# Will this change to a Trainium2 kernel pass its check?

The kernel runs 3 model parts in a row (electra, cnx2, lstm) on the 8 cores of one Trainium2 chip. It is written with Tile and Bass and kept as a source tree under src/, which a build step joins into one file. The check builds it, runs it in the instruction-level simulator with the race detector on, and compares the outputs with a reference. The source before the change passes.

## The change

~~~diff
--- a/src/cnx2/config.py
+++ b/src/cnx2/config.py
@@ -5,5 +5,6 @@
 MAIN, HALO, TAPS = 48, 3, 7
 WINDOW = MAIN + 2 * HALO
 EPS = 1e-6
+HALVES = (slice(0, 3), slice(3, 6))
 WIDTHS = (WINDOW, MAIN)
 
--- a/src/cnx2/conv.py
+++ b/src/cnx2/conv.py
@@ -1,17 +1,24 @@
-from src.common.kit import F32, P
+from src.common.kit import BF, F32, P
 from src.common.norms import row_norm
 from src.common.turns import turn
-from src.cnx2.config import DIM, EPS, KD, MAIN, TAPS
-from src.common.kit import BF
-def run(kit, work, psum, ex, b):
-    nc = kit.nc
-    taken, diag, out = kit.tile(f"taken{b}"), kit.tile(f"diag{b}"), kit.tile(f"h_out{b}")
-    ps = psum.tile([P, 1024], F32, name="conv_ps", tag="two")
-    for a in range(KD):
-        for j in range(TAPS):
-            nc.tensor.matmul(ps[0:MAIN, a * P : (a + 1) * P], lhsT=taken[a][:, j : j + MAIN], rhs=diag[:, a, j, :], start=j == 0, stop=j == TAPS - 1)
+from src.cnx2.config import DIM, EPS, HALVES, KD, MAIN, TAPS
+class Conv:
+    def __init__(self, kit, psum, b):
+        self.kit, self.b = kit, b
+        self.ps = psum.tile([P, 1024], F32, name="conv_ps", tag="two")
+    def run(self, half):
+        taken, diag = self.kit.tile(f"taken{self.b}"), self.kit.tile(f"diag{self.b}")
+        for a in range(half.start, half.stop):
+            for j in range(TAPS):
+                out = self.ps[0:MAIN, a * P : (a + 1) * P]
+                self.kit.nc.tensor.matmul(out, lhsT=taken[a][:, j : j + MAIN], rhs=diag[:, a, j, :], start=j == 0, stop=j == TAPS - 1)
+def send(kit, work, psum, ex, b, conv):
+    nc, out = kit.nc, kit.tile(f"h_out{b}")
     h = work.tile([MAIN, DIM], BF, name="c_h")
-    row_norm(kit, work, h[:], ps[0:MAIN, 0:DIM], kit.tile(f"c_g_a{b}")[:], kit.tile(f"c_b_a{b}")[:], EPS, DIM // 2)
-    nc.vector.tensor_copy(out[:], turn(kit, psum, h[:], KD))
-    ex.gather((kit.h_in[:], out[:], "R p a t -> S p R a t"))
+    row_norm(kit, work, h[:], conv.ps[0:MAIN, 0:DIM], kit.tile(f"c_g_a{b}")[:], kit.tile(f"c_b_a{b}")[:], EPS, DIM // 2)
+    for i, half in enumerate(HALVES):
+        ps = turn(kit, psum, h[:, half.start * P : half.stop * P], KD // 2)
+        copy = nc.scalar.copy if i else nc.vector.tensor_copy
+        copy(out[:, half, :], ps)
+        ex.gather((kit.h_in[:, :, half, :], out[:, half, :], "R p a t -> S p R a t"))
 
--- a/src/cnx2/down.py
+++ b/src/cnx2/down.py
@@ -1,6 +1,6 @@
 from src.common.kit import ALU, F32, P
 from src.cnx2 import grn
-from src.cnx2.config import HALO, KD, KH, MAIN, ROWS, WIDTHS, WINDOW
+from src.cnx2.config import HALO, HALVES, KD, KH, MAIN, ROWS, WIDTHS, WINDOW
 def product(kit, psum, b, hid, a, tag):
     ps = psum.tile([P, 512], F32, name=f"c_down_{tag}", tag=tag)
     for k in range(KH):
@@ -12,7 +12,7 @@
     out = kit.tile(f"y_out{b}")
     kit.nc.gpsimd.memset(out[:, 0, :, 0:HALO], 0.0)
     kit.nc.gpsimd.memset(out[:, 7, :, WINDOW - HALO :], 0.0)
-def partial(kit, work, psum, ex, b):
+def partial(kit, work, psum, ex, b, meanwhile=None):
     nc, plain, out = kit.nc, kit.plain, kit.tile(f"y_out{b}")
     lo = (WIDTHS[b] - MAIN) // 2
     size = grn.sizes(kit, work, b)
@@ -22,28 +22,33 @@
         nc.scalar.copy(plain[:, a, :], product(kit, psum, b, kit.tile(f"hid{b}"), a, "one"))
         if a == 1:
             grn.send(kit, psum, ex, b, size)
-    for a in range(KD):
-        ps = product(kit, psum, b, kit.tile(f"scaled{b}"), a, "one")
-        if a == 0:
-            inverse = grn.inverse(kit, work, psum, b)
-        by_core = lambda x: x.rearrange("p (s t) -> p s t", t=MAIN)
-        nc.vector.scalar_tensor_tensor(out[:, :, a, lo : lo + MAIN], by_core(ps), inverse[:], by_core(plain[:, a, :]), ALU.mult, ALU.add)
-    if lo:
-        nc.scalar.copy(out[:, 1:8, :, 0:lo], out[:, 0:7, :, MAIN : MAIN + lo])
-        nc.vector.tensor_copy(out[:, 0:7, :, lo + MAIN :], out[:, 1:8, :, lo : 2 * lo])
-    ex.scatter((landing(kit, b), out[:], "R p S a t -> S p R a t"))
+            if meanwhile:
+                meanwhile()
+    by_core = lambda x: x.rearrange("p (s t) -> p s t", t=MAIN)
+    for half in HALVES:
+        for a in range(half.start, half.stop):
+            ps = product(kit, psum, b, kit.tile(f"scaled{b}"), a, "one")
+            if a == 0:
+                inverse = grn.inverse(kit, work, psum, b)
+            nc.vector.scalar_tensor_tensor(out[:, :, a, lo : lo + MAIN], by_core(ps), inverse[:], by_core(plain[:, a, :]), ALU.mult, ALU.add)
+        if lo:
+            nc.scalar.copy(out[:, 1:8, half, 0:lo], out[:, 0:7, half, MAIN : MAIN + lo])
+            nc.vector.tensor_copy(out[:, 0:7, half, lo + MAIN :], out[:, 1:8, half, lo : 2 * lo])
+        ex.scatter((landing(kit, b)[:, :, half, :], out[:, :, half, :], "R p S a t -> S p R a t"))
 def reduce(kit, psum, b):
     nc, width = kit.nc, WIDTHS[b]
-    parts, xb, low = landing(kit, b), kit.tile(f"xb{b}"), kit.tile(f"u{b + 1}")
-    ps = psum.tile([P, 512], F32, name="sum_ps", tag="small")
-    total = ps[:, 0 : KD * width].rearrange("p (a t) -> p a t", a=KD)
-    for r in range(8):
-        nc.tensor.matmul(total, lhsT=kit.ident[:], rhs=parts[:, r, :, :], start=r == 0, stop=r == 7)
+    parts, xb, low, totals = landing(kit, b), kit.tile(f"xb{b}"), kit.tile(f"u{b + 1}"), []
     kit.t[f"taken{b + 1}"] = [low[:, a, :] for a in range(KD)]
+    for half in HALVES:
+        ps = psum.tile([P, 512], F32, name="sum_ps", tag="one")
+        total = ps[:, 0 : KD // 2 * width].rearrange("p (a t) -> p a t", t=width)
+        for r in range(8):
+            nc.tensor.matmul(total, lhsT=kit.ident[:], rhs=parts[:, r, half, :], start=r == 0, stop=r == 7)
+        totals += [total[:, i, :] for i in range(KD // 2)]
+        for a in range(half.start, half.stop):
+            nc.vector.scalar_tensor_tensor(low[:, a, :], totals[a], kit.c_col(f"ls{b}", a), xb[:, a, :], ALU.mult, ALU.add)
+        yield half, totals
+def keep_full(kit, b, totals):
     for a in range(KD):
-        nc.vector.scalar_tensor_tensor(low[:, a, :], total[:, a, :], kit.c_col(f"ls{b}", a), xb[:, a, :], ALU.mult, ALU.add)
-    return total
-def keep_full(kit, b, total):
-    for a in range(KD):
-        kit.nc.vector.scalar_tensor_tensor(kit.x1_full[:, a, :], total[:, a, :], kit.c_col(f"ls{b}", a), kit.tile(f"xb{b}")[:, a, :], ALU.mult, ALU.add)
+        kit.nc.vector.scalar_tensor_tensor(kit.x1_full[:, a, :], totals[a], kit.c_col(f"ls{b}", a), kit.tile(f"xb{b}")[:, a, :], ALU.mult, ALU.add)
 
--- a/src/cnx2/out.py
+++ b/src/cnx2/out.py
@@ -1,12 +1,14 @@
 from src.common.kit import BF, P
-from src.cnx2.config import DIM, KD, MAIN
-def run(kit, psum, ex):
+from src.cnx2.config import DIM, HALVES, KD, MAIN
+def turned(kit, ex, half):
+    ex.gather((kit.y1T_in[:, :, half, :], kit.u2[:, half, :], "R p a t -> S p R a t"))
+def rows(kit, psum, ex):
     nc = kit.nc
-    ex.gather((kit.y1T_in[:], kit.u2[:], "R p a t -> S p R a t"))
     ps = psum.tile([P, 1024], BF, name="turn_ps", tag="one")
     for a in range(KD):
         nc.tensor.transpose(ps[0:MAIN, a * P : (a + 1) * P], kit.u2[:, a, :], kit.ident[:])
     nc.vector.tensor_copy(kit.y1[:], ps[0:MAIN, 0:DIM])
     ex.gather((kit.y1_d, kit.y1[:], "R p d -> S (R p) d"))
-    nc.sync.dma_start(out=kit.outs[1], in_=kit.y1_d)
+def store(kit):
+    kit.store(kit.outs[1], kit.y1_d)
 
--- a/src/cnx2/up.py
+++ b/src/cnx2/up.py
@@ -1,13 +1,14 @@
 from src.common.kit import ACT, ALU, BF, F32, P
-from src.cnx2.config import KD, KH, MAIN, ROWS
+from src.cnx2.config import HALVES, KD, KH, MAIN, ROWS
 def run(kit, work, psum, b):
     nc, w, hid, squares = kit.nc, kit.tile(f"c_w_up{b}"), kit.tile(f"hid{b}"), kit.tile(f"squares{b}")
-    for m in range(KH):
-        ps = psum.tile([P, 512], F32, name="c_up_ps", tag="one")
-        for k in range(KD):
-            nc.tensor.matmul(
-                ps[:, 0:ROWS].rearrange("p (r t) -> p r t", t=MAIN), lhsT=w[:, k, m * P : (m + 1) * P], rhs=kit.h_in[:, :, k, :], start=k == 0, stop=k == KD - 1
-            )
+    banks = [psum.tile([P, 512], F32, name="c_up_ps", tag="one") for _ in range(KH)]
+    for half in HALVES:
+        for m, ps in enumerate(banks):
+            out = ps[:, 0:ROWS].rearrange("p (r t) -> p r t", t=MAIN)
+            for k in range(half.start, half.stop):
+                nc.tensor.matmul(out, lhsT=w[:, k, m * P : (m + 1) * P], rhs=kit.h_in[:, :, k, :], start=k == 0, stop=k == KD - 1)
+    for m, ps in enumerate(banks):
         nc.scalar.activation(hid[:, m, :], ps[:, 0:ROWS], ACT.Gelu_apprx_tanh, bias=kit.c_col(f"b_up{b}", m), scale=1.0)
         dump = work.tile([P, ROWS], BF, name="squared")
         nc.vector.scalar_tensor_tensor(dump[:], hid[:, m, :], 1.0, hid[:, m, :], ALU.mult, ALU.mult, accum_out=squares[:, m : m + 1])
--- a/src/common/kit.py
+++ b/src/common/kit.py
@@ -5,6 +5,7 @@
 AX = mybir.AxisListType
 CORES = 8
 P = 128
+STORE = 1024
 class Kit:
     def __init__(self, tc, ins, outs):
         whole = lambda x: x[(slice(None),) * len(x.shape)]
@@ -21,6 +22,8 @@
         if self._pid is None:
             self._pid = self.nc.sync.partition_id()
         return self._pid
+    def store(self, out, src):
+        self.nc.sync.dma_start(out=out, in_=src, max_dma_last_dim=STORE)
     def tile(self, name):
         return self.t[name] if name in self.t else self.sb[name]
 def rows(start, count):
--- a/src/electra/out.py
+++ b/src/electra/out.py
@@ -3,5 +3,5 @@
     y0 = kit.y0
     ex.gather((kit.y0_d[FIRST:, :], y0[HALO : HALO + MAIN, :], "R p d -> S (R p) d"), (kit.y0_d[0:FIRST, :], y0[WINDOW:OWN, :], "R p d -> S (R p) d"))
 def store(kit):
-    kit.nc.sync.dma_start(out=kit.outs[0], in_=kit.y0_d)
+    kit.store(kit.outs[0], kit.y0_d)
 
--- a/src/lstm/gates.py
+++ b/src/lstm/gates.py
@@ -7,7 +7,7 @@
     nc, x = kit.nc, kit.y1T_in
     for t in range(GROUPS):
         out = tiles[g][:, t * FILL * BATCH : (t + 1) * FILL * BATCH]
-        for k in range(K):
+        for k in sorted(range(K), key=lambda k: k % 6 // 3):
             nc.tensor.matmul(
                 out.rearrange("p (r w) -> p r w", r=2), lhsT=gate_columns(kit.w_in[:, k, :], g, t), rhs=x[:, 2 * q : 2 * q + 2, k % 6, :],
                 start=t == 0 and k == 0, stop=False, skip_group_check=True,
--- a/src/lstm/leave.py
+++ b/src/lstm/leave.py
@@ -15,5 +15,5 @@
     nc.vector.tensor_tensor(y2[:], v[:], kit.l_norm[:, 2, :], ALU.add)
     ex.gather((landing(kit, q), y2[:], "R (g i) c -> S (R i) (g c)", dict(i=PIECE)))
 def store(kit, q):
-    kit.nc.sync.dma_start(out=kit.outs[2][q * CHUNK * BATCH : (q + 1) * CHUNK * BATCH, :], in_=landing(kit, q))
+    kit.store(kit.outs[2][q * CHUNK * BATCH : (q + 1) * CHUNK * BATCH, :], landing(kit, q))
 
--- a/src/schedule.py
+++ b/src/schedule.py
@@ -6,8 +6,9 @@
 from src.common.psum import Banks
 from src.common.stream import Stream
 from src.electra import attention, ffn, load as electra_load, mix, out as electra_out, plan as electra_plan, qkv
-from src.cnx2 import conv, down, enter, load as cnx2_load, out as cnx2_out, plan as cnx2_plan, taps, up
-from src.cnx2.config import BLOCKS, HALO, KD, MAIN, WINDOW
+from src.cnx2 import down, enter, load as cnx2_load, out as cnx2_out, plan as cnx2_plan, taps, up
+from src.cnx2.config import BLOCKS, HALO, HALVES, KD, MAIN, WINDOW
+from src.cnx2.conv import Conv, send
 from src.lstm import load as lstm_load, plan as lstm_plan, start, tables
 from src.electra.config import HEAD, OWN
 from src.lstm.config import BATCH, CHUNK, CHUNKS, DIM, TRAIL
@@ -15,7 +16,7 @@
 ENGINES = {getattr(mybir.EngineType, x) for x in ("PE", "Activation", "DVE", "Pool", "SP")}
 def run(tc, ins, outs):
     kit = Kit(tc, ins, outs)
-    ex = Exchange(kit, 34)
+    ex = Exchange(kit, 40)
     with tc.tile_pool(name="arena", bufs=1) as pool, tc.tile_pool(name="work", bufs=2) as work, tc.tile_pool(name="banks", bufs=1, space=bass.MemoryType.PSUM) as banks:
         kit.sb = Arena(pool, consts.buffers() + electra_plan.buffers() + cnx2_plan.buffers() + lstm_plan.buffers())
         psum = Banks(banks)
@@ -56,38 +57,47 @@
     taps.build(kit, 0, range(3, 6))
     ffn.down(kit, work, psum)
     stream.run(cnx2_load.rest(kit))
-    electra_out.send(kit, ex)
 def second_layer(kit, ex, work, psum, stream):
     nc = kit.nc
     psum.use(one=[0, 1, 2, 3], two=[4], small=[6])
     enter.run(kit, psum)
-    enter.residual(kit, 0, kit.taken0, 0, WINDOW, masked=True)
+    conv = Conv(kit, psum, 0)
+    for half in HALVES:
+        conv.run(half)
     for b in range(BLOCKS):
-        conv.run(kit, work, psum, ex, b)
+        send(kit, work, psum, ex, b, conv)
         if b == 0:
+            enter.residual(kit, 0, kit.taken0, 0, WINDOW, masked=True)
             taps.build(kit, 1, range(2))
             taps.build(kit, 1, range(2, 3), nc.scalar)
         else:
             tables.build(kit, work, psum)
             tables.norm_vectors(kit, psum)
-            down.keep_full(kit, 0, total)
+            down.keep_full(kit, 0, totals)
             enter.residual(kit, 1, [kit.x1_full[:, a, :] for a in range(KD)], HALO, MAIN)
             start.run(kit, psum)
         warm.spin(kit, psum, 6)
         up.run(kit, work, psum, b)
-        down.partial(kit, work, psum, ex, b)
         if b == 0:
+            stream.hold(kit.hid0[0:1, 0, 0:16])
+            stream.run(lstm_load.feed_forward(kit))
+        down.partial(kit, work, psum, ex, b, meanwhile=None if b else lambda: electra_out.send(kit, ex))
+        if b == 0:
+            electra_out.store(kit)
             taps.build(kit, 1, range(3, 5))
             taps.build(kit, 1, range(5, 6), nc.scalar)
+            conv = Conv(kit, psum, 1)
         warm.spin(kit, psum, 7)
-        total = down.reduce(kit, psum, b)
-        if b == 0:
-            electra_out.store(kit)
-            stream.run(lstm_load.feed_forward(kit))
-    cnx2_out.run(kit, psum, ex)
+        for half, totals in down.reduce(kit, psum, b):
+            if b == 0:
+                conv.run(half)
+            else:
+                cnx2_out.turned(kit, ex, half)
+    cnx2_out.rows(kit, psum, ex)
 def third_layer(kit, ex, work, psum, stream):
     psum.use(gates_a=[0, 1], gates_b=[2, 3], one=[4, 5, 6])
     for q in range(CHUNKS):
         stream.run(lstm_load.residual(kit, q))
+    cnx2_out.store(kit)
     Pipeline(kit, work, psum, ex).run()
 
~~~

## Review

The change splits the second layer's exchange into halves, reorders sends and adds a store limit. In which order does src/schedule.py issue the stages, and where do stream.hold, stream.run and the bank plans stand before the change?

~~~text
$ cat -n src/schedule.py | sed -n '13,92p'
13	from src.lstm.config import BATCH, CHUNK, CHUNKS, DIM, TRAIL
14	from src.lstm.pipeline import Pipeline
15	ENGINES = {getattr(mybir.EngineType, x) for x in ("PE", "Activation", "DVE", "Pool", "SP")}
16	def run(tc, ins, outs):
17	    kit = Kit(tc, ins, outs)
18	    ex = Exchange(kit, 34)
19	    with tc.tile_pool(name="arena", bufs=1) as pool, tc.tile_pool(name="work", bufs=2) as work, tc.tile_pool(name="banks", bufs=1, space=bass.MemoryType.PSUM) as banks:
20	        kit.sb = Arena(pool, consts.buffers() + electra_plan.buffers() + cnx2_plan.buffers() + lstm_plan.buffers())
21	        psum = Banks(banks)
22	        zone.lay_out(kit, heads=HEAD, own=OWN, blocks=KD * MAIN, width=KD * WINDOW, trail=TRAIL)
23	        ex.landing("zone", "size_in0", "size_in1", "y1T_in")
24	        ex.landing(*[f"o_in{q}" for q in range(CHUNKS)], *[f"{name}{q}" for q in range(2) for name in ("hT_in", "part_in")])
25	        ex.landing_in_dram("y0_d", [640, 512], BF)
26	        ex.landing_in_dram("y1_d", [384, 768], BF)
27	        for q in range(CHUNKS - 1):
28	            ex.landing_in_dram(f"y2_d{q}", [CHUNK * BATCH, DIM], BF)
29	        with ex.open(), tc.manual_schedule(engines=ENGINES):
30	            stream = Stream(kit)
31	            first_layer(kit, ex, work, psum, stream)
32	            second_layer(kit, ex, work, psum, stream)
33	            third_layer(kit, ex, work, psum, stream)
34	def first_layer(kit, ex, work, psum, stream):
35	    stream.run(electra_load.first(kit))
36	    consts.build(kit)
37	    psum.use(one=[0, 1, 2, 3, 4, 5, 6])
38	    warm.spin(kit, psum, 8)
39	    columns = [electra_load.vectors(kit), cnx2_load.vectors(kit), lstm_load.vectors(kit)]
40	    for c in columns:
41	        stream.run(c.loads("act"))
42	    stream.run(electra_load.own_rows(kit) + electra_load.rest(kit) + lstm_load.back(kit))
43	    qkv.run(kit, psum)
44	    psum.use(two=[0, 2], mix=[4], low=[6], high=[7])
45	    attention.run(kit, work, psum)
46	    psum.use(one=[0, 1, 2, 3, 4, 5, 6])
47	    mix.send(kit, ex)
48	    stream.hold(kit.mix_in[0:1, 0, 0:16])
49	    stream.run(cnx2_load.first(kit) + lstm_load.small(kit) + lstm_load.drive(kit))
50	    for c in columns[1:]:
51	        c.turn(psum)
52	    taps.build(kit, 0, range(3))
53	    warm.spin(kit, psum, 6)
54	    mix.run(kit, work, psum)
55	    ffn.up(kit, psum)
56	    taps.build(kit, 0, range(3, 6))
57	    ffn.down(kit, work, psum)
58	    stream.run(cnx2_load.rest(kit))
59	    electra_out.send(kit, ex)
60	def second_layer(kit, ex, work, psum, stream):
61	    nc = kit.nc
62	    psum.use(one=[0, 1, 2, 3], two=[4], small=[6])
63	    enter.run(kit, psum)
64	    enter.residual(kit, 0, kit.taken0, 0, WINDOW, masked=True)
65	    for b in range(BLOCKS):
66	        conv.run(kit, work, psum, ex, b)
67	        if b == 0:
68	            taps.build(kit, 1, range(2))
69	            taps.build(kit, 1, range(2, 3), nc.scalar)
70	        else:
71	            tables.build(kit, work, psum)
72	            tables.norm_vectors(kit, psum)
73	            down.keep_full(kit, 0, total)
74	            enter.residual(kit, 1, [kit.x1_full[:, a, :] for a in range(KD)], HALO, MAIN)
75	            start.run(kit, psum)
76	        warm.spin(kit, psum, 6)
77	        up.run(kit, work, psum, b)
78	        down.partial(kit, work, psum, ex, b)
79	        if b == 0:
80	            taps.build(kit, 1, range(3, 5))
81	            taps.build(kit, 1, range(5, 6), nc.scalar)
82	        warm.spin(kit, psum, 7)
83	        total = down.reduce(kit, psum, b)
84	        if b == 0:
85	            electra_out.store(kit)
86	            stream.run(lstm_load.feed_forward(kit))
87	    cnx2_out.run(kit, psum, ex)
88	def third_layer(kit, ex, work, psum, stream):
89	    psum.use(gates_a=[0, 1], gates_b=[2, 3], one=[4, 5, 6])
90	    for q in range(CHUNKS):
91	        stream.run(lstm_load.residual(kit, q))
92	    Pipeline(kit, work, psum, ex).run()
~~~

The change moves the sums of reduce from ring small to ring one, and schedule.py line 62 gives the banks of both rings. What is src/common/psum.py built on?

~~~text
$ grep -rnE . src/common/psum.py
1:from concourse import mybir
2:BANK = 2048
3:IDLE = 7
4:class Banks:
5:    def __init__(self, pool):
6:        self.pool, self.rings, self.turn = pool, {}, {}
7:    def use(self, **rings):
8:        self.rings = {"idle": [IDLE]} | rings
9:        self.turn = dict.fromkeys(self.rings, 0)
10:    def tile(self, shape, dtype, name, tag):
11:        ring = self.rings[tag]
12:        first = ring[self.turn[tag] % len(ring)]
13:        self.turn[tag] += 1
14:        size = mybir.dt.size(dtype)
15:        assert shape[1] * size % BANK == 0
16:        return self.pool.tile(shape, dtype, name=name, offset=first * BANK)
~~~

The schedule moves electra_out.send, and schedule.py line 20 hands all buffers to the arena. How does src/common/arena.py place the buffers, and can it let two live tiles share bytes?

~~~text
$ cat -n src/common/arena.py | sed -n '1,45p'
1	from concourse import mybir
2	STAGES = (
3	    "start", "qkv", "attend", "mix", "ffn", "enter", "conv0", "up0", "down0", "conv1", "up1", "down1", "leave", "drive", "steps", "tail",
4	)
5	ALIGN = 32
6	CAPACITY = 176 * 1024
7	class Buffer:
8	    def __init__(self, name, shape, dtype, born, dies):
9	        self.name, self.shape, self.dtype = name, list(shape), dtype
10	        self.born, self.dies = STAGES.index(born), STAGES.index(dies)
11	        size = mybir.dt.size(dtype)
12	        for d in shape[1:]:
13	            size *= d
14	        self.size, self.offset = -(-size // ALIGN) * ALIGN, None
15	def place(buffers):
16	    placed = []
17	    for b in buffers:
18	        at = 0
19	        for other in sorted(placed, key=lambda o: o.offset):
20	            together = other.born <= b.dies and b.born <= other.dies
21	            if together and at < other.offset + other.size and other.offset < at + b.size:
22	                at = other.offset + other.size
23	        b.offset = at
24	        placed.append(b)
25	    return max(b.offset + b.size for b in buffers)
26	def assign(buffers):
27	    life = lambda b: b.dies - b.born
28	    orders = (lambda b: -b.size, lambda b: -life(b) * b.size, lambda b: (-life(b), -b.size), lambda b: (b.born, -b.size), lambda b: (-b.dies, -b.size))
29	    keys = [lambda b, key=key: (life(b) < len(STAGES) - 1, key(b)) for key in orders]
30	    best = min(keys, key=lambda key: place(sorted(buffers, key=key)))
31	    top = place(sorted(buffers, key=best))
32	    need = max(sum(b.size for b in buffers if b.born <= s <= b.dies) for s in range(len(STAGES)))
33	    assert top <= CAPACITY, f"the arena needs {top} bytes a partition, {need} at the fullest stage"
34	    return top
35	class Arena:
36	    def __init__(self, pool, plans):
37	        self.pool, self.tiles = pool, {}
38	        self.plan = {b.name: b for b in plans}
39	        assert len(self.plan) == len(plans), "a name is planned twice"
40	        self.top = assign(plans)
41	    def __getitem__(self, name):
42	        if name not in self.tiles:
43	            b = self.plan[name]
44	            self.tiles[name] = self.pool.tile(b.shape, b.dtype, name=name, offset=b.offset)
45	        return self.tiles[name]
~~~

arena.py line 20 lets buffers share bytes when their stage spans do not meet. A hazard is y0 read later than its planned death: arena.py line 10 reads born and dies for each buffer, and electra_out.send now reads y0 after the size gather of block 0. Until which stage does src/electra/plan.py keep y0?

~~~text
$ cat -n src/electra/plan.py | sed -n '1,32p'
1	from src.common.arena import Buffer
2	from src.common.kit import BF, F32, P
3	from src.electra.config import DIM, HEAD, HID, KD, KH, OWN, ROWS, SPREAD, TILES
4	def buffers():
5	    return [Buffer(f"x_sb{i}", [P, DIM], BF, "start", "qkv") for i in range(TILES)] + [
6	        Buffer("w_qk", [P, KD, 2 * HEAD], BF, "start", "qkv"),
7	        Buffer("w_v", [P, KD, HEAD], BF, "start", "qkv"),
8	        Buffer("b_v", [1, HEAD], BF, "start", "qkv"),
9	        Buffer("e_rows", [P, P], BF, "start", "qkv"),
10	        Buffer("e_cols", [P, P], F32, "start", "ffn"),
11	        Buffer("x_own", [OWN, DIM], BF, "start", "mix"),
12	        Buffer("e_w_o", [HEAD, 8, DIM], BF, "start", "mix"),
13	        Buffer("e_b_o", [1, DIM], BF, "start", "mix"),
14	        Buffer("e_b_down", [1, DIM], BF, "start", "ffn"),
15	        Buffer("e_g_a", [SPREAD, DIM], BF, "start", "mix"),
16	        Buffer("e_b_a", [SPREAD, DIM], BF, "start", "mix"),
17	        Buffer("e_g_m", [SPREAD, DIM], BF, "start", "ffn"),
18	        Buffer("e_b_m", [SPREAD, DIM], BF, "start", "ffn"),
19	        Buffer("e_w_up", [P, KD, HID], BF, "start", "ffn"),
20	        Buffer("e_w_down", [P, KH, DIM], BF, "start", "ffn"),
21	        Buffer("xT", [P, KD, ROWS], BF, "qkv", "qkv"),
22	        Buffer("b_q_scaled", [P, 1], F32, "qkv", "qkv"),
23	        Buffer("qT", [HEAD, ROWS], BF, "qkv", "attend"),
24	        Buffer("kT", [HEAD, ROWS], BF, "qkv", "attend"),
25	        Buffer("v", [P, TILES, HEAD], BF, "qkv", "attend"),
26	        Buffer("pT", [P, TILES, ROWS], BF, "attend", "attend"),
27	        Buffer("mix_out", [HEAD, 8, OWN], BF, "attend", "mix"),
28	        Buffer("x1", [OWN, DIM], BF, "mix", "ffn"),
29	        Buffer("x1T", [P, KD, OWN], BF, "ffn", "ffn"),
30	        Buffer("e_hid", [P, KH, OWN], BF, "ffn", "ffn"),
31	        Buffer("y0", [OWN, DIM], BF, "ffn", "tail"),
32	    ]
~~~

The plan keeps y0 to tail. New hazard: totals moved to ring one, which psum.py line 12 reuses after four tiles, while keep_full reads them later. Which psum tiles and tags do all files take?

~~~text
$ grep -rnE 'psum\.tile|tag=|turn\(kit|psum\.use|product\(' src
src/electra/mix.py:8:    ps = psum.tile([P, 512], F32, name="o_ps", tag="one")
src/electra/attention.py:11:        ps = self.ps[i] = self.psum.tile([P, 1024], F32, name="score_ps", tag="two")
src/electra/attention.py:25:        self.turned[i] = turn(kit, self.psum, p[:, 0 : SPLIT * P], SPLIT, tag="low"), turn(kit, self.psum, p[:, SPLIT * P :], TILES - SPLIT, tag="high")
src/electra/attention.py:35:        mix = self.psum.tile([P, 1024], F32, name="mix_ps", tag="mix")
src/electra/ffn.py:7:    nc.vector.tensor_copy(kit.x1T[:], turn(kit, psum, kit.x1[:], KD))
src/electra/ffn.py:9:        ps = psum.tile([P, 512], F32, name="up_ps", tag="one")
src/electra/ffn.py:15:    ps = psum.tile([P, 512], F32, name="down_ps", tag="one")
src/electra/qkv.py:7:        ps = turn(kit, psum, kit.tile(f"x_sb{i}")[:], KD)
src/electra/qkv.py:13:        ps = psum.tile([P, 512], F32, name="qk_ps", tag="one")
src/electra/qkv.py:20:    ps = psum.tile([P, 512], F32, name="v_ps", tag="low")
src/cnx2/down.py:4:def product(kit, psum, b, hid, a, tag):
src/cnx2/down.py:5:    ps = psum.tile([P, 512], F32, name=f"c_down_{tag}", tag=tag)
src/cnx2/down.py:22:        nc.scalar.copy(plain[:, a, :], product(kit, psum, b, kit.tile(f"hid{b}"), a, "one"))
src/cnx2/down.py:26:        ps = product(kit, psum, b, kit.tile(f"scaled{b}"), a, "one")
src/cnx2/down.py:38:    ps = psum.tile([P, 512], F32, name="sum_ps", tag="small")
src/cnx2/grn.py:13:    ps = psum.tile([P, 512], F32, name="size_ps", tag="small")
src/cnx2/grn.py:19:    ps = psum.tile([P, 512], F32, name="size_ps", tag="small")
src/cnx2/conv.py:9:    ps = psum.tile([P, 1024], F32, name="conv_ps", tag="two")
src/cnx2/conv.py:15:    nc.vector.tensor_copy(out[:], turn(kit, psum, h[:], KD))
src/cnx2/enter.py:6:    ps = turn(kit, psum, kit.y0[0:WINDOW, :], 4)
src/cnx2/up.py:6:        ps = psum.tile([P, 512], F32, name="c_up_ps", tag="one")
src/cnx2/out.py:6:    ps = psum.tile([P, 1024], BF, name="turn_ps", tag="one")
src/schedule.py:37:    psum.use(one=[0, 1, 2, 3, 4, 5, 6])
src/schedule.py:44:    psum.use(two=[0, 2], mix=[4], low=[6], high=[7])
src/schedule.py:46:    psum.use(one=[0, 1, 2, 3, 4, 5, 6])
src/schedule.py:62:    psum.use(one=[0, 1, 2, 3], two=[4], small=[6])
src/schedule.py:89:    psum.use(gates_a=[0, 1], gates_b=[2, 3], one=[4, 5, 6])
src/common/warm.py:3:    bank = psum.tile([P, 512], F32, name="idle_bank", tag="idle")
src/common/columns.py:25:        ps = psum.tile([P, 1024], BF, name="cols_ps", tag="one")
src/common/turns.py:2:def turn(kit, psum, src, count, width=P, tag="one", size=1024):
src/common/turns.py:4:    ps = psum.tile([P, size], BF, name="turn_ps", tag=tag)
src/lstm/gates.py:5:    return [psum.tile([P, 512], F32, name=tag, tag=tag) for tag in TAGS]
src/lstm/norm.py:9:    ps = psum.tile([P, 512], F32, name="n_ps", tag="one")
src/lstm/norm.py:14:    ps = psum.tile([P, 512], F32, name="n_ps", tag="one")
src/lstm/norm.py:25:    ps = psum.tile([P, 1024], BF, name="turn_ps", tag="one")
src/lstm/start.py:7:    ps = psum.tile([P, 1024], BF, name="turn_ps", tag="one")
src/lstm/start.py:14:    ps = psum.tile([P, 1024], BF, name="turn_ps", tag="one")
src/lstm/tables.py:10:    ps = psum.tile([P, 1024], BF, name="turn_ps", tag="one")
src/lstm/tables.py:18:        ps = psum.tile([P, 512], F32, name="norm8_ps", tag="one")
src/lstm/mlp.py:6:        ps = psum.tile([P, 512], F32, name="mup_ps", tag="one")
(43 lines in all)
~~~

turns.py line 2 defaults to one, and tables.py takes tiles of ring one as well. What does src/lstm/tables.py build on psum, between the reduce of block 0 and keep_full?

~~~text
$ cat -n src/lstm/tables.py | sed -n '1,22p'
1	from src.common.kit import ALU, AX, BF, F32, P
2	from src.lstm.config import CELLS, PIECE
3	def build(kit, work, psum):
4	    nc = kit.nc
5	    same = work.tile([P, PIECE], F32, name="same_row")
6	    nc.vector.tensor_reduce(same[:], kit.ident[:].rearrange("p (r i) -> p i r", i=PIECE), axis=AX.X, op=ALU.add)
7	    nc.vector.tensor_scalar(kit.mean8[:].rearrange("p (r i) -> p r i", i=PIECE), same[:].unsqueeze(1).to_broadcast([P, 8, PIECE]), 0.125, None, ALU.mult)
8	    nc.vector.memset(kit.spread[:], 0.0)
9	    nc.vector.tensor_copy(kit.spread[:, 112:128], same[:])
10	    ps = psum.tile([P, 1024], BF, name="turn_ps", tag="one")
11	    summed, core = work.tile([P, 8], F32, name="core_sum"), work.tile([P, 8], BF, name="same_core")
12	    nc.vector.tensor_reduce(summed[:], kit.ident[:].rearrange("p (r i) -> p r i", i=PIECE), axis=AX.X, op=ALU.add)
13	    nc.vector.tensor_copy(core[:], summed[:])
14	    nc.tensor.transpose(ps[0:8, 0:P], core[:], kit.ident[:])
15	    nc.vector.tensor_copy(kit.pick8[:], ps[0:8, 0:P])
16	def norm_vectors(kit, psum):
17	    for i in range(3):
18	        ps = psum.tile([P, 512], F32, name="norm8_ps", tag="one")
19	        kit.nc.tensor.matmul(ps[:, 0:CELLS], lhsT=kit.pick8[:], rhs=kit.norm8[:, i, :], start=True, stop=True)
20	        kit.nc.vector.tensor_copy(kit.l_norm[:, i, :], ps[:, 0:CELLS])
21	def columns_of(kit, r):
22	    return kit.spread[:, 112 - PIECE * r : 240 - PIECE * r]
~~~

The bank count of up.run in the change needs KH against the four banks of ring one. Which constants of config.py give HID and KH?

~~~text
$ grep -rnE 'KH|KD\b.*=|ROWS.*=|HID.*=|DIM.*=|held|BLOCKS|CHUNKS? *=|CHUNK|_pid|BATCH.*=' src
src/electra/mix.py:12:    v = work.tile([OWN, DIM], F32, name="residual")
src/electra/config.py:1:ROWS, DIM, HID, HEAD = 640, 512, 2048, 64
src/electra/config.py:3:KD = DIM // 128
src/electra/config.py:4:KH = HID // 128
src/electra/plan.py:3:from src.electra.config import DIM, HEAD, HID, KD, KH, OWN, ROWS, SPREAD, TILES
src/electra/plan.py:20:        Buffer("e_w_down", [P, KH, DIM], BF, "start", "ffn"),
src/electra/plan.py:30:        Buffer("e_hid", [P, KH, OWN], BF, "ffn", "ffn"),
src/electra/attention.py:16:        low, p, total = self.work.tile([P, 1], F32, name="minus_max"), self.work.tile([P, ROWS], BF, name="p"), self.work.tile([P, 1], F32, name="p_sum")
src/electra/attention.py:17:        nc.vector.tensor_reduce(low[:], ps[:, 0:ROWS], axis=AX.X, op=ALU.max, negate=True)
src/electra/attention.py:18:        nc.scalar.activation(p[:], ps[:, 0:ROWS], ACT.Exp, bias=low[:], scale=1.0, accum_out=total[:])
src/electra/ffn.py:4:from src.electra.config import DIM, EPS, KD, KH, OWN
src/electra/ffn.py:8:    for m in range(KH):
src/electra/ffn.py:17:    for m in range(KH):
src/electra/ffn.py:18:        nc.tensor.matmul(ps[0:OWN, :], lhsT=kit.e_hid[:, m, :], rhs=kit.e_w_down[:, m, :], start=False, stop=m == KH - 1)
src/electra/ffn.py:19:    v = work.tile([OWN, DIM], F32, name="residual")
src/cnx2/down.py:3:from src.cnx2.config import HALO, KD, KH, MAIN, ROWS, WIDTHS, WINDOW
src/cnx2/down.py:6:    for k in range(KH):
src/cnx2/down.py:7:        kit.nc.tensor.matmul(ps[:, 0:ROWS], lhsT=kit.tile(f"c_w_down{b}")[:, k, a * P : (a + 1) * P], rhs=hid[:, k, :], start=k == 0, stop=k == KH - 1)
src/cnx2/down.py:10:    return kit.y_in[:, 0 : 8 * KD * WIDTHS[b]].rearrange("p (r a t) -> p r a t", r=8, a=KD)
src/cnx2/down.py:39:    total = ps[:, 0 : KD * width].rearrange("p (a t) -> p a t", a=KD)
src/cnx2/grn.py:2:from src.cnx2.config import ALL_HID, EPS, KH
src/cnx2/grn.py:5:    size, gain = work.tile([P, KH], F32, name="size"), work.tile([P, KH], F32, name="grn_gain")
src/cnx2/grn.py:6:    nc.gpsimd.tensor_tensor(size[:], kit.tile(f"squares{b}")[:], kit.half[:].to_broadcast([P, KH]), ALU.pow)
src/cnx2/grn.py:8:    for m in range(KH):
src/cnx2/grn.py:14:    nc.tensor.matmul(ps[0:1, 0:KH], lhsT=kit.ones_f[:, 0:1], rhs=size[:], start=True, stop=True)
src/cnx2/grn.py:15:    nc.vector.tensor_reduce(mine[:], ps[0:1, 0:KH], axis=AX.X, op=ALU.add)
src/cnx2/config.py:1:ROWS, DIM, HID = 384, 768, 384
src/cnx2/config.py:2:ALL_HID = 3072
src/cnx2/config.py:3:BLOCKS = 2
src/cnx2/config.py:4:KD, KH = DIM // 128, HID // 128
src/cnx2/plan.py:3:from src.cnx2.config import BLOCKS, DIM, HID, KD, KH, MAIN, ROWS, TAPS, WIDTHS, WINDOW
src/cnx2/plan.py:15:    for b in range(BLOCKS):
src/cnx2/plan.py:22:            Buffer(f"c_w_down{b}", [P, KH, DIM], BF, "enter", f"down{b}"),
src/cnx2/plan.py:25:            Buffer(f"xb{b}", [P, KD, w], F32, "enter" if b == 0 else "conv1", f"down{b}"),
src/cnx2/plan.py:27:            Buffer(f"hid{b}", [P, KH, ROWS], BF, f"up{b}", f"down{b}"),
src/cnx2/plan.py:28:            Buffer(f"scaled{b}", [P, KH, ROWS], BF, f"up{b}", f"down{b}"),
src/cnx2/plan.py:29:            Buffer(f"squares{b}", [P, KH], F32, f"up{b}", f"up{b}"),
src/cnx2/conv.py:13:    h = work.tile([MAIN, DIM], BF, name="c_h")
src/cnx2/taps.py:3:def build(kit, b, channel_tiles=range(KD), engine=None):
src/cnx2/up.py:2:from src.cnx2.config import KD, KH, MAIN, ROWS
(87 lines in all)
~~~

turns.py line 2 defaults to one, and tables.py lines 10 and 18 take four more tiles of ring one before keep_full reads totals, so the totals banks come round. The pages on Tile may state the rule for an offset tile over a live tile in words. Which lines of docs speak of tile release, offsets, overlap, deadlock or stale reads?

~~~text
$ grep -rnE '[Oo]verlap|releas|offset=|deadlock|stale|later tile|manual_schedule' docs
(library or docs, not printed)
~~~

docs/SKILL.md line 167 names offset tiles and manual_schedule together, without the rule, and the grep cut its row short. Which page does that row name for the rule on offset tiles and manual_schedule?

~~~text
$ cat -n docs/SKILL.md | sed -n '166,168p'
(library or docs, not printed)
~~~

Row 167 of docs/SKILL.md names programming-models/02-tile.md with its sections Manual schedule and Tile offsets. In which file under docs do the section headings Tile offsets and Manual schedule stand, and at which lines?

~~~text
$ grep -rnE '^#+ .*(Tile offsets|Manual schedule|Critical sections|What Tile does not)' docs
(library or docs, not printed)
~~~

The grep pointed to docs/trainium-docs/programming-models/02-tile.md, line 46 for Tile offsets and line 182 for Manual schedule. What do lines 46 to 66 say of an older tile that is still used after a newer tile took its bytes?

~~~text
$ cat -n docs/trainium-docs/programming-models/02-tile.md | sed -n '46,66p'
(library or docs, not printed)
~~~

Tile-offset line 48 of 02-tile.md says that the first write to a tile placed with offset= is held until every older tile written to its bytes is used for the last time, which closes overwriting but opens a cycle: tables.py lines 10 to 15 against keep_full. The grep pointed to 02-tile.md line 182 for Manual schedule, and schedule.py line 15 lists five engines for it. Does each engine keep the traced order there, so that the DVE copies of tables.py stand ahead of keep_full?

~~~text
$ cat -n docs/trainium-docs/programming-models/02-tile.md | sed -n '182,200p'
(library or docs, not printed)
~~~

Section Manual schedule of 02-tile.md says that inside the region each listed engine keeps its own traced order and Tile adds the data waits, so the cycle between tables.build and keep_full stands. The keyword max_dma_last_dim and the limits on half slices stay open.

## Verdict

1. The change moves the block 0 sums from ring small (bank 6, down.py line 38) to two tiles of ring one, banks 0 to 3 (schedule.py line 62); keep_full still reads them in block 1.
2. psum.py lines 12 and 13 rotate the ring. After the two sums come two turns in send (turns.py line 2 defaults to one); the fifth tile, in tables.py line 10, takes the first sum's bank. Before, bank 6 was not in ring one.
3. Page 02-tile.md, lines 46 to 62: the first write to a tile placed with offset= waits for the last use of any older tile written on its bytes. The transpose of tables.py line 14 therefore waits for keep_full on nc.vector. Inside the manual_schedule region each listed engine, the vector engine among them, keeps its traced order, and the nc.vector copy of line 15, which waits for that transpose, stands ahead of keep_full. This is a cycle, so an overwrite does not occur. This risk weighs most: deadlock.
4. Closed: y0 lives to tail (src/electra/plan.py line 31); up.run needs KH = 384 / 128 = 3 of four banks.
5. Open: the count of 40, max_dma_last_dim, and the limits on half slices. Any refusal while tracing would come before the cycle; this is weighed as less likely.

Forecast: deadlock.

## The check

~~~text
tile_stack_electra_cnx2_lstm.py: 44 modules, 1139 lines
E   concourse.bass_interp.DeadlockException: Deadlock detected!
E   Tile x_cols0_1441 (needed by I-3547, InstRemoteWaitInc from src/common/stream.py:10) is waiting for a slot of tag 'offset=86688 bytes=384 bufs=1 align_bytes=32' of pool 'arena' (bufs=1); live tiles on the bytes of that tag's free slots: plain_975.
E   Tile turn_ps_1202 (needed by I-1207, InstMatmult from src/lstm/tables.py:14) is waiting for a slot of tag 'offset=4096 bytes=2048 bufs=1 align_bytes=32' of pool 'banks' (bufs=1); all of that tag's slots are held by sum_ps_1102.
E   If the tiles on a line above must be live at the same time, raise bufs= for their tag or give some of them another tag.
E   If tiles on the same bytes must be live at the same time, give one of them other bytes, for example with offset= or a larger ring window.
Core 0 deadlocked waiting for tile slot x_cols0_1441 (space=SB, bytes=49152, tag=Some("offset=86688 bytes=384 bufs=1 align_bytes=32_arena_95")) in I-3547
Core 0 deadlocked waiting for tile slot turn_ps_1202 (space=PSUM, bytes=262144, tag=Some("offset=4096 bytes=2048 bufs=1 align_bytes=32_banks_101")) in I-1207
(cores stuck: [0]; every core's waits and its program are in check.log)
1 failed
~~~

## Finding the cause

The message names turn_ps_1202 of src/lstm/tables.py line 14, waiting for bytes at 4096 of banks, which is bank 2, held by sum_ps_1102; it does not say who still reads that tile. Which waits and readers does check.log list around both tiles?

~~~text
$ grep -rnE 'sum_ps|turn_ps_1202|keep_full|down\.py:5|tables\.py' check.log
5:Core 0, ins I-1209, InstTensorCopy from src/lstm/tables.py:15 deadlocked waiting for instruction I-1207, InstMatmult from src/lstm/tables.py:14 to complete in instruction I-1209
6:Core 0, ins I-1211, InstMatmult from src/lstm/tables.py:19 deadlocked waiting for instruction I-1209, InstTensorCopy from src/lstm/tables.py:15 to complete in instruction I-1211
7:Core 0, ins I-1211, InstMatmult from src/lstm/tables.py:19 deadlocked waiting for instruction I-1207, InstMatmult from src/lstm/tables.py:14 to start in instruction I-1211
8:Core 0, ins I-1213, InstTensorCopy from src/lstm/tables.py:20 deadlocked waiting for instruction I-1211, InstMatmult from src/lstm/tables.py:19 to complete in instruction I-1213
9:Core 0, ins I-1213, InstTensorCopy from src/lstm/tables.py:20 deadlocked waiting for instruction I-1209, InstTensorCopy from src/lstm/tables.py:15 to start in instruction I-1213
10:Core 0, ins I-1215, InstMatmult from src/lstm/tables.py:19 deadlocked waiting for instruction I-1209, InstTensorCopy from src/lstm/tables.py:15 to complete in instruction I-1215
11:Core 0, ins I-1215, InstMatmult from src/lstm/tables.py:19 deadlocked waiting for instruction I-1211, InstMatmult from src/lstm/tables.py:19 to start in instruction I-1215
12:Core 0, ins I-1216, InstTensorCopy from src/lstm/tables.py:20 deadlocked waiting for instruction I-1215, InstMatmult from src/lstm/tables.py:19 to complete in instruction I-1216
13:Core 0, ins I-1216, InstTensorCopy from src/lstm/tables.py:20 deadlocked waiting for instruction I-1213, InstTensorCopy from src/lstm/tables.py:20 to start in instruction I-1216
14:Core 0, ins I-1218, InstMatmult from src/lstm/tables.py:19 deadlocked waiting for instruction I-1209, InstTensorCopy from src/lstm/tables.py:15 to complete in instruction I-1218
15:Core 0, ins I-1218, InstMatmult from src/lstm/tables.py:19 deadlocked waiting for instruction I-1215, InstMatmult from src/lstm/tables.py:19 to start in instruction I-1218
16:Core 0, ins I-1219, InstTensorCopy from src/lstm/tables.py:20 deadlocked waiting for instruction I-1218, InstMatmult from src/lstm/tables.py:19 to complete in instruction I-1219
17:Core 0, ins I-1219, InstTensorCopy from src/lstm/tables.py:20 deadlocked waiting for instruction I-1216, InstTensorCopy from src/lstm/tables.py:20 to start in instruction I-1219
18:Core 0, ins I-1221, InstTensorScalarPtr from src/cnx2/down.py:53 deadlocked waiting for instruction I-1219, InstTensorCopy from src/lstm/tables.py:20 to start in instruction I-1221
19:Core 0, ins I-1222, InstTensorScalarPtr from src/cnx2/down.py:53 deadlocked waiting for instruction I-1221, InstTensorScalarPtr from src/cnx2/down.py:53 to start in instruction I-1222
20:Core 0, ins I-1223, InstTensorScalarPtr from src/cnx2/down.py:53 deadlocked waiting for instruction I-1222, InstTensorScalarPtr from src/cnx2/down.py:53 to start in instruction I-1223
[cut]
~~~

The schedule was printed before the change alone; src now holds the changed kernel. In which order do the changed lines stand between send of block 1 and start.run, where keep_full is called?

~~~text
$ cat -n src/schedule.py | sed -n '60,103p'
60	def second_layer(kit, ex, work, psum, stream):
61	    nc = kit.nc
62	    psum.use(one=[0, 1, 2, 3], two=[4], small=[6])
63	    enter.run(kit, psum)
64	    conv = Conv(kit, psum, 0)
65	    for half in HALVES:
66	        conv.run(half)
67	    for b in range(BLOCKS):
68	        send(kit, work, psum, ex, b, conv)
69	        if b == 0:
70	            enter.residual(kit, 0, kit.taken0, 0, WINDOW, masked=True)
71	            taps.build(kit, 1, range(2))
72	            taps.build(kit, 1, range(2, 3), nc.scalar)
73	        else:
74	            tables.build(kit, work, psum)
75	            tables.norm_vectors(kit, psum)
76	            down.keep_full(kit, 0, totals)
77	            enter.residual(kit, 1, [kit.x1_full[:, a, :] for a in range(KD)], HALO, MAIN)
78	            start.run(kit, psum)
79	        warm.spin(kit, psum, 6)
80	        up.run(kit, work, psum, b)
81	        if b == 0:
82	            stream.hold(kit.hid0[0:1, 0, 0:16])
83	            stream.run(lstm_load.feed_forward(kit))
84	        down.partial(kit, work, psum, ex, b, meanwhile=None if b else lambda: electra_out.send(kit, ex))
85	        if b == 0:
86	            electra_out.store(kit)
87	            taps.build(kit, 1, range(3, 5))
88	            taps.build(kit, 1, range(5, 6), nc.scalar)
89	            conv = Conv(kit, psum, 1)
90	        warm.spin(kit, psum, 7)
91	        for half, totals in down.reduce(kit, psum, b):
92	            if b == 0:
93	                conv.run(half)
94	            else:
95	                cnx2_out.turned(kit, ex, half)
96	    cnx2_out.rows(kit, psum, ex)
97	def third_layer(kit, ex, work, psum, stream):
98	    psum.use(gates_a=[0, 1], gates_b=[2, 3], one=[4, 5, 6])
99	    for q in range(CHUNKS):
100	        stream.run(lstm_load.residual(kit, q))
101	    cnx2_out.store(kit)
102	    Pipeline(kit, work, psum, ex).run()
~~~

check.log shows the chain: tables.py line 14 waits for the slot of sum_ps_1102, lines 15 and 20 wait for it, and down.py line 53 waits behind line 20. schedule.py lines 74 to 76 place keep_full last. Does issuing keep_full ahead of the tables free the bank?

The message names turn_ps_1202 of tables.py line 14, waiting for bank 2 (offset 4096 / 2048), held by sum_ps_1102. The change moved the block 0 sums in down.reduce from ring small to ring one of four banks. After the two sums, send takes two turn tiles, and the tile of tables.build comes round to the first sum's bank. Its transpose waits for the last reader of that sum, keep_full (down.py line 53). schedule.py lines 74 to 76 issue keep_full after the tables, so its vector instructions stand behind the copies of tables.py lines 15 and 20, which wait for that transpose: a cycle. The wait of x_cols0 for plain likely follows from it. The tag="one" of sum_ps set it off, with the place of keep_full unchanged.

~~~diff
--- a/src/schedule.py
+++ b/src/schedule.py
@@ -71,9 +71,9 @@
             taps.build(kit, 1, range(2))
             taps.build(kit, 1, range(2, 3), nc.scalar)
         else:
+            down.keep_full(kit, 0, totals)
             tables.build(kit, work, psum)
             tables.norm_vectors(kit, psum)
-            down.keep_full(kit, 0, totals)
             enter.residual(kit, 1, [kit.x1_full[:, a, :] for a in range(KD)], HALO, MAIN)
             start.run(kit, psum)
         warm.spin(kit, psum, 6)
~~~

The check likely passes: keep_full then stands ahead of the table copies on the vector engine, so the first sum's bank is free before the transpose of tables.py line 14, and the sends, banks and loads keep their order. The stream semaphores and the sends of halves remain unproved risks.

~~~text
tile_stack_electra_cnx2_lstm.py: 44 modules, 1139 lines
Relative error of output 0 in the simulator: 3.222e-03
Relative error of output 1 in the simulator: 4.461e-03
Relative error of output 2 in the simulator: 5.330e-03
1 passed
~~~

The fix was run again with one part left out at a time (lines of the changed kernel):
- src/schedule.py:74: needed; without it: E   AssertionError: Releasing unallocated Tile BassTileRelease(name='I-3776', opcode='TileRelease', engine=EngineType.SP, debug=OpDebugInfo(op_name=None, tensorizer_id=None, filename='
- src/schedule.py:76: needed; without it: E   concourse.bass_interp.DeadlockException: Deadlock detected!

## Why

The change moves the block 0 sums of down.reduce from ring small to ring one, four banks in the second layer. After two sum_ps tiles and two turn tiles of send, the turn_ps of tables.build takes the first sum's bank. The build's message shows the matmul of tables.py line 14 waiting for the slot held by sum_ps. In check.log the copies of tables.py lines 15 and 20 wait behind that matmul, and keep_full, which reads the sums at down.py line 53, waits behind the copies: a cycle. Moving keep_full before tables.build passed; with the later call left in as well, the build deadlocked again.

The build failed when the tables' ring reused the sums' bank with keep_full issued after the tables; it held with the sums in bank 6, outside that ring, and with keep_full issued only before the tables.

Read before the verdict: src/schedule.py:13-92, src/common/arena.py:1-45, src/electra/plan.py:1-32, src/lstm/tables.py:1-22, docs/SKILL.md:166-168, docs/trainium-docs/programming-models/02-tile.md:46-66, docs/trainium-docs/programming-models/02-tile.md:182-200.
